# Will this change to a Trainium2 kernel pass its check?

The kernel runs 3 model parts in a row (glmedge, zamba, falcon3) on the 8 cores of one Trainium2 chip. It is written with Tile and Bass and kept as a source tree under src/, which a build step joins into one file. The check builds it, runs it in the instruction-level simulator with the race detector on, and compares the outputs with a reference. The source before the change passes.

## The change

~~~diff
--- a/src/schedule.py
+++ b/src/schedule.py
@@ -33,7 +33,7 @@
     turn_x(1, False, True)
     loom.weave(qkv.project(k, g, 1), *attend)
     loom.until(lambda: attend[0].done, *attend)
-    k.stream.release(4, behind=k.exchange.last)
+    k.stream.release(12)
     attend.append(Side(attention.attend(k, g, 1, lambda: prologue.squares(k, g, 2))))
     loom.weave(qkv.project(k, g, 2), *attend)
     attend.append(Side(attention.attend(k, g, 2)))
@@ -42,7 +42,7 @@
     loom.weave(wo.attention_out(k, g, 0), attend[1])
     wo.second_norm(k, g, 0)
     z.load_weights()
-    k.stream.release(behind=k.exchange.last)
+    k.stream.release()
     loom.until(lambda: attend[1].done and attend[2].done, *attend)
     loom.weave(wo.attention_out(k, g, 1))
     wo.second_norm(k, g, 1)
@@ -65,7 +65,7 @@
     def turned(i, third):
         yield 1500
         mlp.turn_hidden(k, g, i, third)
-    sides, turns = [last, Side(constants()), Side(keys.turn_keys(k, f, 0), 40000)], {}
+    sides, turns = [last, Side(constants())], {}
     for step in MLP:
         if isinstance(step, tuple):
             loom.weave(mlp.gate_up(k, g, *step), *sides)
@@ -75,6 +75,8 @@
             loom.until(lambda: turns[step, 2].done, *sides)
             loom.weave(mlp.down(k, g, step), *sides)
             sides.append(Side(finished(k, g, z, step)))
+            if step == 0:
+                sides.append(Side(keys.turn_keys(k, f, 0)))
     return sides
 def finished(k, g, z, i):
     end = glmedge_finish.finish(k, g, i)
~~~

## Review

The diff drops the behind argument from two stream releases, raises one count from 4 to 12, and moves keys.turn_keys from the first side list to after step 0 of the MLP loop. What does the whole of src/schedule.py order around these three places?

~~~text
$ cat -n src/schedule.py | sed -n '1,80p'
1	from concourse import mybir
2	from src.common.tables import LOG_EXP
3	from src.common.weave import Side
4	from src.falcon3 import chain as falcon3_chain, keys, rope as falcon3_rope
5	from src.falcon3.plan import Falcon3
6	from src.glmedge import attention, finish as glmedge_finish, mlp, prologue, qkv, wo
7	from src.glmedge.plan import Glmedge
8	from src.zamba import chain, finish as zamba_finish, inproj, out
9	from src.zamba.plan import Zamba
10	ENGINES = {getattr(mybir.EngineType, name) for name in ("PE", "Activation", "DVE", "Pool", "SP")}
11	MLP = ((0, 0), (1, 0), (2, 0), (0, 1), (1, 1), (2, 1), (0, 2), (1, 2), 0, (2, 2), 1, 2)
12	def loads(k, g, z, f):
13	    k.tables.use(LOG_EXP)
14	    g.load_first()
15	    g.load_rest()
16	    k.stream.release(4)
17	    k.read_rank()
18	    k.read_early_rank()
19	    for layer in (g, z, f):
20	        layer.load_vectors()
21	    k.vectors.load("pair")
22	    g.load_own()
23	def attention_part(k, g, z):
24	    loom, attend, due = k.loom, [], k.exchange.due
25	    def turn_x(i, *on_dve):
26	        for half in range(2):
27	            prologue.turn_x(k, g, i, half, on_dve[half])
28	    turn_x(0, True, False)
29	    prologue.squares(k, g, 0)
30	    loom.weave(qkv.project(k, g, 0))
31	    attend.append(Side(attention.attend(k, g, 0, lambda: prologue.squares(k, g, 1), lambda: turn_x(2, True, True))))
32	    attend[0].pass_time(0)
33	    turn_x(1, False, True)
34	    loom.weave(qkv.project(k, g, 1), *attend)
35	    loom.until(lambda: attend[0].done, *attend)
36	    k.stream.release(4, behind=k.exchange.last)
37	    attend.append(Side(attention.attend(k, g, 1, lambda: prologue.squares(k, g, 2))))
38	    loom.weave(qkv.project(k, g, 2), *attend)
39	    attend.append(Side(attention.attend(k, g, 2)))
40	    k.vectors.take_pairs()
41	    loom.reach(due["a", 0], *attend)
42	    loom.weave(wo.attention_out(k, g, 0), attend[1])
43	    wo.second_norm(k, g, 0)
44	    z.load_weights()
45	    k.stream.release(behind=k.exchange.last)
46	    loom.until(lambda: attend[1].done and attend[2].done, *attend)
47	    loom.weave(wo.attention_out(k, g, 1))
48	    wo.second_norm(k, g, 1)
49	    def last_tile():
50	        yield k.exchange.left(("a", 2))
51	        yield from wo.attention_out(k, g, 2, side=True)
52	        yield 900
53	        wo.second_norm(k, g, 2)
54	    return Side(last_tile())
55	def mlp_part(k, g, z, f, last):
56	    loom = k.loom
57	    def constants():
58	        while not last.done:
59	            yield 500
60	        k.vectors.load("column", "row")
61	        yield 12000
62	        k.vectors.turn()
63	        z.make_constants()
64	        f.make_constants()
65	    def turned(i, third):
66	        yield 1500
67	        mlp.turn_hidden(k, g, i, third)
68	    sides, turns = [last, Side(constants()), Side(keys.turn_keys(k, f, 0), 40000)], {}
69	    for step in MLP:
70	        if isinstance(step, tuple):
71	            loom.weave(mlp.gate_up(k, g, *step), *sides)
72	            turns[step] = Side(turned(*step))
73	            sides.append(turns[step])
74	        else:
75	            loom.until(lambda: turns[step, 2].done, *sides)
76	            loom.weave(mlp.down(k, g, step), *sides)
77	            sides.append(Side(finished(k, g, z, step)))
78	    return sides
79	def finished(k, g, z, i):
80	    end = glmedge_finish.finish(k, g, i)
~~~

The lines 36, 45 and 68 show the three places; line 44 calls z.load_weights() just before the second release. Lines 1 to 80 of src/schedule.py showed the order up to the MLP sides but not its end. What follows line 80, and where is keys.turn_keys for other indices placed?

~~~text
$ cat -n src/schedule.py | sed -n '80,150p'
80	    end = glmedge_finish.finish(k, g, i)
81	    while i not in g.x2:
82	        yield next(end)
83	    after = next(end, 0)
84	    yield k.exchange.left(("b", i)) + 3000
85	    yield from inproj.factors(k, z, i)
86	    if after:
87	        yield 1000
88	        yield from end
89	def zamba_part(k, g, z, f, sides):
90	    loom = k.loom
91	    turned = Side(keys.turn_keys(k, f, 1))
92	    ends, before = [turned], []
93	    def first_output():
94	        yield from zamba_finish.finish(k, z, 0, g.x2[0])
95	        yield 1200
96	        while not turned.done:
97	            yield 500
98	        falcon3_rope.spread_zero(k, f)
99	        yield from falcon3_chain.decode(k, f, z.x3[0], lambda: z.sent == 3)
100	    z.start()
101	    for i in range(3):
102	        rest = sides + ends
103	        loom.until(lambda: i in z.row, *rest)
104	        k.stream.need("values")
105	        loom.weave(inproj.project_steps_and_states(k, z, i), *before, *rest)
106	        first = Side(chain.decays_and_links(k, z, i))
107	        loom.weave(inproj.project_values(k, z, i, (0, 1)), *before, first, *rest)
108	        if i:
109	            loom.until(lambda: before[0].done, *before, first, *rest)
110	            k.stream.need("out")
111	            loom.weave(out.project_out(k, z, i - 1), first, *rest)
112	            if i == 2:
113	                k.root.store()
114	            ends.append(Side(first_output() if i == 1 else zamba_finish.finish(k, z, i - 1, g.x2[i - 1])))
115	            rest = sides + ends
116	        loom.weave(inproj.project_values(k, z, i, (2, 3)), first, *rest)
117	        before = [Side(chain.values_and_mix(k, z, i))]
118	        k.stream.need("gate")
119	        loom.weave(inproj.project_gate(k, z, i), first, *before, *rest)
120	        loom.until(lambda: first.done, first, *before, *rest)
121	    loom.until(lambda: before[0].done, *before, *ends)
122	    loom.weave(out.project_out(k, z, 2), *ends)
123	    k.root.store()
124	    ends.append(Side(zamba_finish.finish(k, z, 2, g.x2[2])))
125	    loom.until(lambda: all(side.done for side in sides + ends), *sides, *ends)
126	def run(k):
127	    g, z, f = Glmedge(k), Zamba(k), Falcon3(k)
128	    with k.tc.manual_schedule(engines=ENGINES):
129	        loads(k, g, z, f)
130	        sides = mlp_part(k, g, z, f, attention_part(k, g, z))
131	        f.load_weights()
132	        k.loom.stream.wait = 0
133	        zamba_part(k, g, z, f, sides)
~~~

The lines 91 to 99 build turn_keys(k, f, 1) as a side in zamba_part, after sides from mlp_part that include turn_keys 0, and line 132 sets the stream wait to 0. What do release, need, flow and _next in the stream file do with count and behind?

~~~text
$ cat -n src/common/stream.py | sed -n '1,80p'
1	from collections import deque
2	from concourse import mybir
3	from src.common.arena import Place
4	from src.common.types import BF16, P
5	DEPTH, RUN = 16, 512
6	SHORT = 4
7	RATE = 400.0
8	BEHIND = mybir.DependencyInfo(mybir.DependencyClass.Sync, mybir.DependencyReason.DATA)
9	class Stream:
10	    def __init__(self, k):
11	        self.k, self.turn, self.queue, self.rate = k, 0, deque(), RATE
12	        self.ring = [k.tc.alloc_semaphore(f"stream_{n}") for n in range(DEPTH)]
13	        self.short = [k.tc.alloc_semaphore(f"short_{n}") for n in range(SHORT)]
14	        self.mark = None
15	    def load(self, tile, *pieces, run=RUN, ring=None):
16	        ring = ring or self.ring
17	        sem = ring[self.turn % len(ring)]
18	        self.turn += 1
19	        with self.k.tc.tile_critical(name=f"load_{self.turn}", done={(sem, 16 * len(pieces)): [tile]}) as section:
20	            for dst, src in pieces:
21	                self.k.nc.sync.dma_start(dst, src, max_dma_last_dim=run).then_inc(sem, 16)
22	        return section
23	    def add(self, label, tile, *pieces, run=RUN):
24	        self.queue.append((label, tile, pieces, run))
25	    def _next(self, follow=None):
26	        _, tile, pieces, run = self.queue.popleft()
27	        section = self.load(tile, *pieces, run=run, ring=self.short)
28	        if follow:
29	            self.k.tc.add_manual_dep(section, follow, BEHIND, reason="the stream follows PE, or lets a send pass")
30	        return sum(dst.nbytes() for dst, _ in pieces)
31	    def flow(self):
32	        while True:
33	            yield self._next(self.mark) / self.rate if self.queue else 500
34	    def release(self, count=None, behind=None):
35	        for _ in range(count or len(self.queue)):
36	            self._next(behind)
37	            behind = None
38	    def need(self, label):
39	        while any(one[0] == label for one in self.queue):
40	            self._next(self.mark)
41	class Weight:
42	    VIEWS = {"tile": "(n p) c -> p n c", "run": "(p n) c -> p n c", "pair": "(r p j) c -> p r j c"}
43	    def __init__(self, k, place, name, rows, columns, each, order="tile"):
44	        self.k, self.each, self.order, self.tiles = k, each, order, []
45	        for first in range(0, rows // P, each):
46	            at = Place(place.region, place.offset + first * columns * 2)
47	            self.tiles.append(k.arena.tile(at, [P, each, columns], BF16, f"{name}_{first}"))
48	    def loads(self, source):
49	        pairs = self.order == "pair"
50	        view = source.rearrange(self.VIEWS[self.order], p=P, **({"j": 2} if pairs else {}))
51	        step = self.each // 2 if pairs else self.each
52	        for i, tile in enumerate(self.tiles):
53	            to = tile[:].rearrange("p (r j) c -> p r j c", j=2) if pairs else tile[:]
54	            yield tile, (to, view[:, i * step : i * step + step])
55	    def add(self, label, source):
56	        for tile, piece in self.loads(source):
57	            self.k.stream.add(label, tile, piece)
58	    def __getitem__(self, at):
59	        n, columns = at if isinstance(at, tuple) else (at, slice(None))
60	        return self.tiles[n // self.each][:, n % self.each, columns]
61	    def tiles_of(self, first, last):
62	        return self.tiles[first // self.each : -(-last // self.each)]
63	def in_turn(*each):
64	    for loads in zip(*each):
65	        yield from loads
~~~

The stream file gives a manual dependency to the first released load when behind is set. The third place of the diff moves keys.turn_keys. What memory does src/falcon3/keys.py take, and on which engines does it write?

~~~text
$ cat -n src/falcon3/keys.py | sed -n '1,60p'
1	from src.common.transposes import turn
2	from src.common.types import BF16, P
3	from src.falcon3.config import BATCH, CACHE, HEAD
4	from src.falcon3.plan import KEYS, KEYS_T
5	PAIRS = BATCH // 4
6	def load_pair(k, f, half, n):
7	    raw = k.arena.tile(KEYS[half], [P, 2, 2 * HEAD], BF16, f"keys{half}", n)
8	    first = 2 * (PAIRS * half + n)
9	    source = f.cached("k_past", slice(first, first + 2))
10	    k.stream.load(raw, *((raw[:, b, :], source[:, b, :]) for b in range(2)))
11	    return raw
12	def turn_keys(k, f, half):
13	    f.keys[half] = k.arena.tile(KEYS_T[half], [P, BATCH // 2, 2, CACHE], BF16, f"keys_t{half}")
14	    raw = [load_pair(k, f, half, n) for n in range(PAIRS)]
15	    yield 20000
16	    for n in range(PAIRS):
17	        yield 3000
18	        bank = k.arena.single("keys_bank", BF16)[:].rearrange("p (n f) -> p n f", n=8)
19	        turn(k.nc, k.consts, bank, [raw[n][:, b, (2 * s + e) * P : (2 * s + e + 1) * P] for b in range(2) for e in range(2) for s in range(2)])
20	        copy = k.nc.vector.tensor_copy if n % 2 else k.nc.scalar.copy
21	        copy(f.keys[half][:, 2 * n : 2 * n + 2], bank.rearrange("p (b e s) f -> p b e (s f)", b=2, e=2))
~~~

src/schedule.py takes Side from src/common/weave.py and hands the sides to the loom. How do weave, until, reach and pass_time advance the sides and the stream?

~~~text
$ cat -n src/common/weave.py | sed -n '1,80p'
1	COLUMNS_PER_NS = 1.5
2	class Side:
3	    def __init__(self, steps, wait=0):
4	        self.steps, self.wait, self.done = steps, wait, False
5	    def pass_time(self, ns):
6	        self.wait -= ns
7	        while not self.done and self.wait <= 0:
8	            wait = next(self.steps, None)
9	            self.done, self.wait = wait is None, wait or 0
10	    def drain(self):
11	        for _ in self.steps:
12	            pass
13	        self.done = True
14	def drain(*sides):
15	    for side in sides:
16	        side.drain()
17	class Loom:
18	    def __init__(self):
19	        self.clock, self.stream = 0, None
20	    def _pass_time(self, ns, sides):
21	        self.clock += ns
22	        for side in sides:
23	            side.pass_time(ns)
24	    def weave(self, main, *sides):
25	        for columns in main:
26	            ns = columns / COLUMNS_PER_NS
27	            self._pass_time(ns, sides)
28	            self.stream.pass_time(ns)
29	    def until(self, ready, *sides):
30	        while not ready():
31	            self._pass_time(250, sides)
32	    def reach(self, time, *sides):
33	        self.until(lambda: self.clock >= time, *sides)
~~~

release takes its loads from the front of the queue, and line 16 of src/schedule.py releases 4 just after g.load_rest(). Which tiles does src/glmedge/plan.py place and which loads go through the stream?

~~~text
$ cat -n src/glmedge/plan.py | sed -n '1,80p'
1	from concourse import bass
2	from src.common.arena import Place
3	from src.common.stream import Weight
4	from src.common.types import BF16, F32, KT, OWN, P, TILES, WIDTH
5	from src.glmedge.config import HIDDEN, NAME, THIRD
6	WQ, WK, WV = Place("qkv", 0), Place("qkv", 8192), Place("qkv", 12288)
7	WO, GATE_UP, DOWN = Place("wo", 0), Place("gate_up", 0, 2048, 24), Place("down", 0)
8	X, X_OWN = Place("down", 0, 4096, TILES), Place("temp_a", 7680)
9	COS, SIN, GAIN, GAIN_RAW = (Place("const", at) for at in (3456, 3648, 3840, 3904))
10	STATS, FACTORS = Place("temp_b", 14080, 32, 16), Place("const", 4064, 32, TILES)
11	QK, TURNED_QK, BY_COS, BY_SIN = (Place("temp_b", at) for at in (0, 1536, 2304, 3072))
12	V, K_T, Q_T = Place("temp_b", 3840, 256, TILES), Place("temp_b", 4608), Place("temp_b", 5376, 512, 2)
13	PROBS, PROBS_T, MIXED = Place("temp_b", 6400, 1536, 2), Place("temp_b", 9472, 1536, 2), Place("temp_b", 12544, 512, TILES)
14	SILU, HID, HID_T = Place("temp_a", 0, 512, 2), Place("temp_a", 1024, 512, 4), Place("temp_a", 3072, 1536, TILES)
15	class GateUp:
16	    def __init__(self, k):
17	        self.k = k
18	        self.tiles = [k.arena.tile(GATE_UP, [P, 2, 2, THIRD], BF16, "gate_up", n) for n in range(3 * KT // 2)]
19	    def add(self, gate, up):
20	        for n, tile in enumerate(self.tiles):
21	            third, pair = n // (KT // 2), n % (KT // 2)
22	            columns = slice(third * THIRD, third * THIRD + THIRD)
23	            view = lambda source: source[pair * 2 * P : (pair + 1) * 2 * P, columns].rearrange("(p j) c -> p j c", j=2)
24	            self.k.stream.add("gate and up", tile, *((tile[:, :, s, :], view(source)) for s, source in enumerate((gate, up))))
25	    def __getitem__(self, at):
26	        third, n = at
27	        return self.tiles[third * KT // 2 + n // 2][:, n % 2].rearrange("p s c -> p (s c)")
28	    def tiles_of(self, third, first, last):
29	        return self.tiles[(third * KT + first) // 2 : (third * KT + last) // 2]
30	class Glmedge:
31	    def __init__(self, k):
32	        self.k, self.w = k, k.of(NAME)
33	        tile = k.arena.tile
34	        self.x = [tile(X, [P, WIDTH], BF16, "x", i) for i in range(TILES)]
35	        self.x_own = tile(X_OWN, [P, TILES, OWN], BF16, "x_own")
36	        self.wq, self.wk, self.wv = (Weight(k, at, name, WIDTH, n, 8, "run") for at, name, n in ((WQ, "wq", 256), (WK, "wk", P), (WV, "wv", P)))
37	        self.wo = Weight(k, WO, "wo", WIDTH, OWN, 8)
38	        self.gate_up = GateUp(k)
39	        self.down = Weight(k, DOWN, "down", HIDDEN, WIDTH, 1)
40	        self.cos, self.sin = tile(COS, [P, TILES, 32], BF16, "cos"), tile(SIN, [P, TILES, 32], BF16, "sin")
41	        self.k_t = tile(K_T, [P, TILES * P], BF16, "k_t")
42	        self.v, self.x1, self.factor, self.factor_m, self.qk, self.hid, self.hid_t = {}, {}, {}, {}, {}, {}, {}
43	        self.rounded, self.x2 = {}, {}
44	    def stat(self, n, width=1, place=STATS):
45	        return self.k.arena.tile(place, [P, width], F32, "stat", n)
46	    def load_first(self):
47	        k, w = self.k, self.w
48	        load = lambda *args: k.stream.load(*args, run=4096)
49	        load(self.x[0], (self.x[0][:], w["x"][:P, :]))
50	        raw = k.arena.tile(GAIN_RAW, [P, KT], BF16, "gain_raw")
51	        self.gain = k.arena.tile(GAIN, [P, KT], F32, "gain")
52	        load(raw, (raw[:], w["g_a"].rearrange("(p n) -> p n", p=P)))
53	        k.nc.vector.tensor_copy(self.gain[:], raw[:])
54	        for tile, name in ((self.cos, "cos"), (self.sin, "sin")):
55	            load(tile, (tile[:], w[name].rearrange("(i p) c -> p i c", p=P)))
56	        first, second = zip(*(tuple(weight.loads(w[name])) for weight, name in ((self.wq, "w_q"), (self.wk, "w_k"), (self.wv, "w_v"))))
57	        for tile, piece in (*first, *second):
58	            load(tile, piece)
59	        for i in range(1, TILES):
60	            load(self.x[i], (self.x[i][:], w["x"][i * P : i * P + P, :]))
61	    def load_vectors(self):
62	        self.k.vectors.pair("g_m", self.w["g_m"])
63	    def load_own(self):
64	        own = self.w["x"][:, bass.ds(self.k.early_rank * OWN, OWN)].rearrange("(i p) c -> p i c", p=P)
65	        self.k.nc.gpsimd.dma_start(self.x_own[:], own)
66	    def load_rest(self):
67	        k, w = self.k, self.w
68	        for tile, piece in self.wo.loads(w["w_o"]):
69	            k.stream.load(tile, piece)
70	        self.gate_up.add(w["w_gate"], w["w_up"])
71	        self.down.add("down", w["w_down"])
~~~

Line 44 of src/schedule.py calls z.load_weights() before the second release, and line 100 calls z.start(). Which weights does src/zamba/plan.py queue and into which memory?

~~~text
$ cat -n src/zamba/plan.py | sed -n '1,80p'
1	from concourse import bass
2	from src.common.arena import Place
3	from src.common.stream import Weight
4	from src.common.types import ALU, BF16, F32, KT, P, TILES, TOKENS, WIDTH
5	from src.zamba.config import ALL_CHANNELS, CHANNELS, GROUPS, HEADS, NAME, STATE, TAPS
6	WZ, WVAL, WBC, WDT, WO = Place("zin", 0), Place("zin", 16384), Place("zin", 32768), Place("zin", 36864), Place("qkv", 0)
7	SKIP, FACTORS = Place("const", 3936), Place("const", 4064, 32, TILES)
8	U, INTER, TAPS_D, SKIP_D = (Place("temp_b", at) for at in (0, 3872, 14592, 19712))
9	VAL_T, GATED = Place("temp_b", 4896), Place("temp_b", 4896)
10	PUT, GET = Place("temp_b", 5920, 256, TILES), Place("temp_b", 6688)
11	VAL_DT, MIX_T, DECAYED = Place("temp_b", 6944), Place("temp_b", 6944), Place("temp_b", 7968, 1024, 2)
12	STEPS, FADE, CROSS = Place("temp_b", 10016), Place("temp_b", 10016), Place("temp_b", 12064)
13	FACTOR_ROW, DIAGONAL, DECAYS = Place("temp_b", 12832, 512, 2), Place("temp_b", 13856), Place("temp_b", 14368)
14	SILU_Z, SMALL, STATS = Place("temp_b", 20736, 1024, 2), Place("temp_b", 22784, 32, 5), Place("temp_b", 14464, 32, 4)
15	TILES_U = CHANNELS // P + 1
16	class Zamba:
17	    def __init__(self, k):
18	        self.k, self.w = k, k.of(NAME)
19	        self.factor, self.row, self.u_bank, self.steps, self.silu_z = ({} for _ in range(5))
20	        self.x, self.e, self.dt, self.log, self.fade, self.decays = ({} for _ in range(6))
21	        self.put, self.get, self.cross, self.val_t, self.decayed, self.gated, self.mix_t, self.x3 = ({} for _ in range(8))
22	        self.sent = 0
23	    def small(self, n, name, dtype=F32):
24	        return self.k.arena.tile(SMALL, [P, HEADS], dtype, name, n)
25	    def stat(self, n):
26	        return self.k.arena.tile(STATS, [P, 1], F32, "zstat", n)
27	    def end_factor(self, i):
28	        return self.k.arena.tile(FACTORS, [P, 1], F32, "end_factor", i)
29	    def parts(self, rank):
30	        group = rank // 2 * STATE
31	        starts = (rank * CHANNELS, ALL_CHANNELS + group, ALL_CHANNELS + GROUPS * STATE + group)
32	        return [bass.ds(start, width) for start, width in zip(starts, (CHANNELS, STATE, STATE))]
33	    def load_vectors(self):
34	        w, v = self.w, self.k.vectors
35	        v.pair("g_a_zamba", w["g_a"])
36	        v.column("g_o", w["g_o"].rearrange("(n c) -> n c", c=P))
37	        def rows(view):
38	            values, put, get = (w["taps"][:, columns] for columns in self.parts(self.k.early_rank))
39	            for m in range(TILES_U - 1):
40	                yield view[TAPS * m : TAPS * m + TAPS, :], values[:, m * P : m * P + P]
41	            yield view[TAPS * m + TAPS :, :STATE], put
42	            yield view[TAPS * m + TAPS :, STATE:], get
43	        v.columns("taps", TAPS * TILES_U, rows)
44	        for name in ("dt_bias", "a_log", "skip"):
45	            v.spread(name, w[name][:])
46	    def make_constants(self):
47	        k, nc, v = self.k, self.k.nc, self.k.vectors
48	        self.bias, self.rate = v.on_all("dt_bias"), v.on_all("a_log")
49	        k.tables.exp(self.rate, self.rate)
50	        nc.vector.tensor_scalar_mul(self.rate, self.rate, -1.0)
51	        skip = k.arena.tile(SKIP, [P, CHANNELS // P], F32, "skip")
52	        for half in range(2):
53	            rows = slice(half * STATE, half * STATE + STATE)
54	            nc.vector.tensor_copy(skip[rows, :], v.on_all("skip")[rows, half::2])
55	        self.skip_d = self._diagonals(SKIP_D, skip[:], "skip_d")
56	        self.taps_d = self._diagonals(TAPS_D, v["taps"], "taps_d")
57	    def start(self):
58	        self.u = self.k.arena.tile(U, [P, TILES_U, TAPS - 1 + TOKENS], BF16, "u")
59	        self.k.nc.vector.memset(self.u[:, :, : TAPS - 1], 0.0)
60	    def _diagonals(self, place, columns, name):
61	        n = columns.shape[1]
62	        out = self.k.arena.tile(place, [P, n, P], BF16, name)
63	        ident = self.k.consts.ident[:].unsqueeze(1).to_broadcast([P, n, P])
64	        self.k.nc.gpsimd.tensor_tensor(out[:], ident, columns.unsqueeze(2).to_broadcast([P, n, P]), ALU.mult)
65	        return out
66	    def load_weights(self):
67	        k, w, add = self.k, self.w, self.k.stream.add
68	        self.wz, self.wval = (Weight(k, at, name, WIDTH, CHANNELS, 2, "pair") for at, name in ((WZ, "wz"), (WVAL, "wval")))
69	        self.wdt = k.arena.tile(WDT, [P, KT, HEADS], BF16, "wdt")
70	        self.wbc = k.arena.tile(WBC, [P, KT, 2 * STATE], BF16, "wbc")
71	        values, put, get = (w["w_u"][:, columns] for columns in self.parts(k.rank))
72	        rows, tiles = "(r p j) c -> p r j c", "p (r j) c -> p r j c"
73	        both = ((put, slice(0, STATE)), (get, slice(STATE, 2 * STATE)))
74	        by_j = lambda t, order, j: t.rearrange(order, j=2, **({"p": P} if order == rows else {}))[:, :, j]
75	        add("states", self.wdt, *((by_j(self.wdt[:], tiles, j), by_j(w["w_dt"], rows, j)) for j in range(2)))
76	        add("states", self.wbc, *((by_j(self.wbc[:, :, at], tiles, j), by_j(source, rows, j)) for source, at in both for j in range(2)))
77	        for tile, (dst, src) in self.wval.loads(values):
78	            add("values", tile, *((dst[:, :, j], src[:, :, j]) for j in range(2)))
79	        self.wz.add("gate", w["w_z"])
80	        self.wo = Weight(k, WO, "zwo", CHANNELS, WIDTH, 1)
~~~

zamba/plan.py line 8 puts U at temp_b 0. Where does src/falcon3/plan.py place the key tiles and the raw tile that keys.py uses?

~~~text
$ cat -n src/falcon3/plan.py | sed -n '1,80p'
1	from src.common.arena import Place
2	from src.common.stream import Weight
3	from src.common.types import ALU, BF16, P, WIDTH
4	from src.falcon3.config import BATCH, FIRST, HEAD, HEADS, NAME, STEP
5	WQ, WK, WV, WO = Place("gate_up", 0), Place("gate_up", 16384), Place("gate_up", 24576), Place("gate_up", 32768)
6	VALUES, KEYS_T = Place("down", 0), (Place("wo", 0), Place("down", 16384))
7	SEL, SEL_X, BY_ROW = Place("const", 3968), Place("const", 4000), Place("const", 4224)
8	KEYS = Place("temp_b", 0, 2048, 4), Place("temp_a", 0, 2048, 4)
9	BY_COS, BY_SIN, TURNED, V_NEW, PART = (Place("temp_a", at) for at in (0, 1024, 2048, 2560, 0))
10	Q_SPREAD, SCORES, PROBS = Place("temp_a", 4096), Place("temp_a", 4096), Place("temp_a", 5152)
11	X_T, OUT = Place("temp_a", 6144), Place("temp_a", 6144)
12	Q_T, K_NEW, DIAGONAL, P_NEW, MIX_T, FACTOR, STATS, SQUARES, PROBS_T = (
13	    Place("temp_a", at) for at in (7168, 7296, 7360, 7424, 7488, 7616, 7680, 7712, 5696)
14	)
15	ROWS_T, SENT = Place("temp_a", 7840), Place("temp_a", 3072)
16	class Falcon3:
17	    def __init__(self, k):
18	        self.k, self.w, self.keys = k, k.of(NAME), {}
19	    def tile(self, place, shape, dtype, name):
20	        return self.k.arena.tile(place, shape, dtype, name)
21	    def load_vectors(self):
22	        w, v = self.w, self.k.vectors
23	        v.pair("g_a_falcon", w["g_a"])
24	        for name in ("cos", "sin"):
25	            v.spread(name, w[name][0, :])
26	    def make_constants(self):
27	        nc = self.k.nc
28	        self.cos, self.sin = self.k.vectors.on_all("cos"), self.k.vectors.on_all("sin")
29	        nc.vector.memset(self.cos[96:, :], 1.0)
30	        nc.vector.memset(self.sin[96:, :], 0.0)
31	        self.by_row = self.tile(BY_ROW, [P, HEADS, 4, 4], BF16, "by_row")
32	        self.sel, self.sel_x = self.tile(SEL, [P, 4, 4], BF16, "sel"), self.tile(SEL_X, [P, 2, BATCH], BF16, "sel_x")
33	        self._ones(self.by_row, [[-16, HEADS], [-36, 4], [-1, 4]], 0)
34	        self._ones(self.sel, [[-36, 4], [-1, 4]], 0)
35	        self._ones(self.sel, [[-36, 4], [-1, 4]], -16, clear=False)
36	        self._ones(self.sel_x, [[-STEP * BATCH, 2], [-STEP, BATCH]], -FIRST)
37	    def _ones(self, tile, pattern, base, clear=True):
38	        if clear:
39	            self.k.nc.vector.memset(tile[:], 0.0)
40	        self.k.nc.gpsimd.affine_select(
41	            out=tile[:], in_=tile[:], compare_op=ALU.not_equal, fill=1.0, base=base, pattern=pattern, channel_multiplier=1
42	        )
43	    def load_weights(self):
44	        k, w = self.k, self.w
45	        self.wq, self.wk, self.wv = (
46	            Weight(k, at, f"f{name}", WIDTH, n, 2, "pair") for at, name, n in ((WQ, "wq", HEADS * HEAD), (WK, "wk", HEAD), (WV, "wv", HEAD))
47	        )
48	        for weight, name in ((self.wq, "w_q"), (self.wk, "w_k"), (self.wv, "w_v")):
49	            weight.add("falcon3 qkv", w[name])
50	        self.values = []
51	        for first in range(0, BATCH, 4):
52	            tile = self.tile(Place(VALUES.region, VALUES.offset + first * 1024), [P, 4, 2 * HEAD], BF16, f"values{first}")
53	            source = self.cached("v_past", slice(first, first + 4))
54	            k.stream.add("falcon3 values", tile, *((tile[:, b, :], source[:, b, :]) for b in range(4)))
55	            self.values.append(tile)
56	        self.wo = Weight(k, WO, "fwo", HEADS * HEAD, WIDTH, 1)
57	        self.wo.add("falcon3 out", w["w_o"])
58	    def cached(self, name, batches):
59	        return self.w[name][batches].rearrange("b o (p n) e -> p b (o n e)", p=P)
~~~

falcon3/plan.py line 8 puts raw keys at temp_b 0 with 4 slots of 2048, so bytes are shared: raw keys 0 to 8191 of temp_b against Zamba U at 0. How many columns do gate_up and down in src/glmedge/mlp.py yield, which set how far turn_keys gets?

~~~text
$ cat -n src/glmedge/mlp.py | sed -n '1,80p'
1	from src.common.exchange import sums
2	from src.common.norms import rstd_of_parts
3	from src.common.residual import PARTIAL
4	from src.common.tables import SILU as SILU_SET
5	from src.common.transposes import turn
6	from src.common.types import ACT, ALU, BF16, CORES, KT, OWN, P, WIDTH
7	from src.glmedge.config import EPS, HIDDEN, THIRD
8	from src.glmedge.plan import FACTORS, HID, HID_T, SILU
9	BLOCKS = HIDDEN // P
10	EACH = 4
11	def factor(k, g, i):
12	    g.factor_m[i] = g.stat(i, place=FACTORS)
13	    rstd_of_parts(k, g.factor_m[i][:], sums(k.exchange.b[i][:]), WIDTH, EPS)
14	def gate_up(k, g, i, third):
15	    nc, pipe, turns = k.nc, k.pipe, len(g.hid)
16	    if third == 0:
17	        factor(k, g, i)
18	    bank = k.arena.next_main("gate_up")
19	    silu = k.arena.tile(SILU, [P, THIRD], BF16, "silu", turns)
20	    hid = g.hid[i, third] = k.arena.tile(HID, [P, THIRD], BF16, "hid", turns)
21	    gate, up = bank[:, :THIRD], bank[:, THIRD:]
22	    def evacuate():
23	        factor = g.factor_m[i]
24	        pipe.act(lambda: nc.scalar.activation(silu[:], gate, ACT.Silu, scale=factor[:]))
25	        pipe.dve(lambda: nc.vector.scalar_tensor_tensor(hid[:], up, factor[:], silu[:], ALU.mult, ALU.mult), after_act=1)
26	        return {(pipe.by_act, 1): [], (pipe.by_dve, 1): [factor, bank, silu, hid]}
27	    for first in range(0, KT, EACH):
28	        products = [
29	            (bank[:], k.exchange.operand(i, n), g.gate_up[third, n], n == 0, n == KT - 1) for n in range(first, first + EACH)
30	        ]
31	        used = [k.exchange.b[i], *g.gate_up.tiles_of(third, first, first + EACH)]
32	        if first + EACH < KT:
33	            pipe.piece(products, used + [bank])
34	        else:
35	            k.tables.use(SILU_SET)
36	            pipe.piece(products, used, evacuate)
37	        yield 2 * THIRD * EACH
38	def turn_hidden(k, g, i, third):
39	    if third == 0:
40	        g.hid_t[i] = k.arena.tile(HID_T, [P, BLOCKS, P], BF16, "hid_t", i)
41	    bank = k.arena.single("hid_t", BF16)[:].rearrange("p (n f) -> p n f", n=8)
42	    turn(k.nc, k.consts, bank, [g.hid[i, third][:, :P], g.hid[i, third][:, P:]])
43	    copy = k.nc.scalar.copy if third % 2 else k.nc.vector.tensor_copy
44	    copy(g.hid_t[i][:, 2 * third : 2 * third + 2, :], bank[:, :2, :])
45	def down(k, g, i):
46	    pipe, hid_t = k.pipe, g.hid_t[i]
47	    partial = k.arena.tile(PARTIAL, [P, CORES, OWN + 2], BF16, "partial", i)
48	    for c in range(4):
49	        bank = k.arena.next_main("down")
50	        out = partial[:, 2 * c : 2 * c + 2, :OWN]
51	        products = [(bank[:], hid_t[:, m, :], g.down[m, slice(512 * c, 512 * c + 512)], m == 0, m == BLOCKS - 1) for m in range(BLOCKS)]
52	        evacuate = lambda: pipe.copy_out(c % 2, out, bank[:].rearrange("p (s c) -> p s c", s=2), [bank, partial])
53	        pipe.piece(products, [hid_t, *g.down.tiles], evacuate)
54	        yield 512 * BLOCKS
55	    k.exchange.scatter(("a", i), k.exchange.a[i][:, :, :OWN], partial[:, :, :OWN])
~~~

The constants P, KT, WIDTH, EACH, THIRD and HIDDEN decide the number of columns per step. What values do they have in src?

~~~text
$ grep -rnE '(THIRD|HIDDEN|OWN|WIDTH|TILES|KT|TOKENS|^P|CORES).* = ' src
src/common/root.py:7:PLACE = {arm.logical: arm for arm in (ArmIdentity(n, n=NODE) for n in range(NODE))}
src/common/vectors.py:5:PAIRS_RAW, PAIRS = Place("const", 4160), Place("const", 4192)
src/common/vectors.py:6:MOST, WIDEST, OWNERS = 32, 288, 4
src/common/types.py:6:P = 128
src/common/types.py:7:TOKENS = 384
src/common/types.py:8:TILES = 3
src/common/types.py:9:WIDTH = 2048
src/common/types.py:10:CORES = 8
src/common/types.py:11:OWN = WIDTH // CORES
src/common/types.py:12:KT = WIDTH // P
src/common/residual.py:8:PARTIAL = Place("partial", 0, 4128, 2)
src/zamba/plan.py:10:PUT, GET = Place("temp_b", 5920, 256, TILES), Place("temp_b", 6688)
src/zamba/plan.py:15:TILES_U = CHANNELS // P + 1
src/glmedge/config.py:5:HIDDEN, THIRD = 768, 256
src/glmedge/plan.py:7:WO, GATE_UP, DOWN = Place("wo", 0), Place("gate_up", 0, 2048, 24), Place("down", 0)
src/glmedge/plan.py:8:X, X_OWN = Place("down", 0, 4096, TILES), Place("temp_a", 7680)
src/glmedge/plan.py:13:PROBS, PROBS_T, MIXED = Place("temp_b", 6400, 1536, 2), Place("temp_b", 9472, 1536, 2), Place("temp_b", 12544, 512, TILES)
src/falcon3/plan.py:10:Q_SPREAD, SCORES, PROBS = Place("temp_a", 4096), Place("temp_a", 4096), Place("temp_a", 5152)
src/falcon3/keys.py:5:PAIRS = BATCH // 4
~~~

Weave passes 8192/1.5 = 5461 ns per gate_up and 12288/1.5 = 8192 ns per down, so turn_keys, starting after down 0, likely has all four turns after z.start() takes U at temp_b 0. The schedule adds finished(k, g, z, step) after each down step, and its sends use the exchange. What yields and sends does src/glmedge/finish.py contain?

~~~text
$ cat -n src/glmedge/finish.py | sed -n '1,70p'
1	from src.common.residual import X2, add_parts, send_turned
2	from src.common.types import ALU, BF16, OWN, P, TILES
3	def finish(k, g, i):
4	    yield k.exchange.left(("a", i)) + 1500
5	    total = add_parts(k, k.exchange.a[i][:])
6	    if i == 0:
7	        g.all_x2 = k.arena.tile(X2, [P, TILES, OWN], BF16, "x2")
8	    x2 = g.x2[i] = g.all_x2[:, i, :]
9	    k.nc.vector.tensor_tensor(x2, total, g.x1[i][:], ALU.add)
10	    yield 1000
11	    send_turned(k, i, x2, k.vectors.own("g_a_zamba"))
12	    if i == TILES - 1:
13	        yield k.exchange.left(("b", i)) + 3000
14	        k.root.collect(0, range(TILES), g.all_x2[:])
~~~

src/glmedge/finish.py yields the time left of the exchange plus 1500 before add_parts, and 1000 between the DVE add and send_turned. On which engines do add_parts and send_turned in src/common/residual.py run?

~~~text
$ cat -n src/common/residual.py | sed -n '1,70p'
1	from src.common.arena import Place
2	from src.common.exchange import sums
3	from src.common.norms import sum_squares
4	from src.common.transposes import turn
5	from src.common.types import ALU, BF16, CORES, OWN, P, TILES
6	X1, ROUNDED, X2, X3 = Place("resid", 0, 1024, TILES), Place("resid", 3072, 512, TILES), Place("resid", 3072), Place("resid", 0)
7	SENT, JUNK = Place("resid", 4608, 544, TILES), Place("resid", 6240)
8	PARTIAL = Place("partial", 0, 4128, 2)
9	def add_parts(k, parts):
10	    bank = k.arena.single("parts")
11	    for r in range(CORES):
12	        k.nc.tensor.matmul(bank[:, :OWN], k.consts.ident[:], parts[:, r, :OWN], start=r == 0, stop=r == CORES - 1)
13	    return bank[:, :OWN]
14	def send_turned(k, i, x, gain):
15	    nc = k.nc
16	    sent = k.arena.tile(SENT, [P, OWN + 2], BF16, "sent", i)
17	    junk = k.arena.tile(JUNK, [P, OWN], BF16, "junk")
18	    sum_squares(nc, sums(sent[:]), x, junk[:])
19	    bank = k.arena.single("turned", BF16)[:].rearrange("p (n f) -> p n f", n=8)
20	    turn(nc, k.consts, bank, [x[:, j::2] for j in range(2)])
21	    out = sent[:, :OWN].rearrange("p (n f) -> p n f", n=2)
22	    nc.vector.tensor_tensor(out, bank[:, :2, :], gain.unsqueeze(2).to_broadcast([P, 2, P]), ALU.mult)
23	    k.exchange.gather(("b", i), k.exchange.b[i][:], sent[:])
~~~

Does the check reject the changed kernel on the DVE and PE cycle?

## Verdict

1. The change drops behind at both releases, raises 4 to 12, and starts turn_keys 0 after down 0 instead of at 40000 ns.
2. Releases: line 16 takes 4 loads and line 36 now 12, together 16 of the 24 gate_up tiles; line 45 takes all that is left in the queue, before and after the change. behind (stream.py 28-29) adds one order edge; removing it adds no wait. Reuse of the short semaphores is still open, since tile_critical was not read, and is weighed lower.
3. Old turns: a gate_up lasts 4 x 2048 / 1.5 = 5461 ns, a down 4 x 3072 / 1.5 = 8192 ns. Loads came near 40960 ns; turns 0 and 1 came before MLP end, 9 x 5461 + 3 x 8192 = 73728 ns.
4. New turns: the loads come one pass (1365 ns) into (2, 2). Then 3 x 1365 + 2 x 8192 = 20480 ns remain, so the 20000 wait ends on the last pass and all four turns are written after z.start().
5. z.start() memsets U on DVE, temp_b 0, over raw 0 and 1 (0 to 4095). It waits for their last use, the PE transposes of turns 0 and 1, at about +3000 and +6000 ns.
6. finished(1) writes its DVE add near +1000 and send_turned near +2000. Its PE transposes need that add, which stands behind the memset. PE therefore stops before the key turns, DVE waits on PE: a cycle in the written order. The build likely reports a deadlock.

Forecast: deadlock.

## The check

~~~text
tile_stack_glmedge_zamba_falcon3.py: 48 modules, 1583 lines
E   concourse.bass_interp.DeadlockException: Deadlock detected!
E   Tile u_0_1674 (needed by I-1675, InstMemset from src/zamba/plan.py:59) is waiting for a slot of tag 'offset=189760 bytes=3872 bufs=1 align_bytes=32' of pool 'arena' (bufs=1); live tiles on the bytes of that tag's free slots: keys0_0_1456, keys0_1_1462.
E   If tiles on the same bytes must be live at the same time, give one of them other bytes, for example with offset= or a larger ring window.
Core 0 deadlocked waiting for tile slot u_0_1674 (space=SB, bytes=495616, tag=Some("offset=189760 bytes=3872 bufs=1 align_bytes=32_arena_95")) in I-1675
(cores stuck: [0]; every core's waits and its program are in check.log)
1 failed
~~~

## Finding the cause

The check stops at the build: the memset of U at zamba/plan.py line 59 waits for bytes held by keys0_0 and keys0_1, as forecast. Can a shorter pause before the turns of half 0, with the loads left after down 0, let turns 0 to 2 be written before z.start()?

keys0_0 and keys0_1 hold temp_b 0 to 4095. The change starts turn_keys 0 after down 0 in mlp_part, so its loads come one pass into (2, 2). From there 3 x 1365 + 8 x 2048 = 20480 ns of weaving remain. The yield of 20000 (keys.py line 15) uses them, and the key turns are written after z.start(). Between the memset and those turns, finished(1) writes a DVE add and PE transposes that need it. DVE waits for the key turns on PE, and PE waits for DVE. The moved side sets this off; the two release lines do not take part.

~~~diff
--- a/src/falcon3/keys.py
+++ b/src/falcon3/keys.py
@@ -9,10 +9,10 @@
     source = f.cached("k_past", slice(first, first + 2))
     k.stream.load(raw, *((raw[:, b, :], source[:, b, :]) for b in range(2)))
     return raw
-def turn_keys(k, f, half):
+def turn_keys(k, f, half, pause=20000):
     f.keys[half] = k.arena.tile(KEYS_T[half], [P, BATCH // 2, 2, CACHE], BF16, f"keys_t{half}")
     raw = [load_pair(k, f, half, n) for n in range(PAIRS)]
-    yield 20000
+    yield pause
     for n in range(PAIRS):
         yield 3000
         bank = k.arena.single("keys_bank", BF16)[:].rearrange("p (n f) -> p n f", n=8)
--- a/src/schedule.py
+++ b/src/schedule.py
@@ -76,7 +76,7 @@
             loom.weave(mlp.down(k, g, step), *sides)
             sides.append(Side(finished(k, g, z, step)))
             if step == 0:
-                sides.append(Side(keys.turn_keys(k, f, 0)))
+                sides.append(Side(keys.turn_keys(k, f, 0, 8000)))
     return sides
 def finished(k, g, z, i):
     end = glmedge_finish.finish(k, g, i)
~~~

The check likely passes. The pause ends after 3 x 1365 + 2 x 2048 = 8192 ns, and three turns at two down passes each use the other 12288 ns, so turns 0 to 2 precede z.start(). Turn 3 follows 3000 ns later, before z.row[0] is set, and raw 3 lies at 6144 to 8191, clear of U.

~~~text
tile_stack_glmedge_zamba_falcon3.py: 48 modules, 1583 lines
Relative error of output 0 in the simulator: 4.297e-03
Relative error of output 1 in the simulator: 6.472e-03
Relative error of output 2 in the simulator: 7.220e-03
1 passed
~~~

The fix was run again with one part left out at a time (lines of the changed kernel):
- src/falcon3/keys.py:12: needed; without it: E   TypeError: falcon3_keys__turn_keys() takes 3 positional arguments but 4 were given
- src/falcon3/keys.py:15: needed; without it: E   concourse.bass_interp.DeadlockException: Deadlock detected!
- src/schedule.py:79: needed; without it: E   concourse.bass_interp.DeadlockException: Deadlock detected!

## Why

The change starts keys.turn_keys for half 0 after down 0 in src/schedule.py. Its pause of 20000 ns (src/falcon3/keys.py line 15) then ends on the last pass of down 2, so its PE turns are written after z.start(). There the DVE memset of U (src/zamba/plan.py line 59) waits for keys0_0 and keys0_1, as the build's message says. The message does not show the rest of the cycle; by the source, finished(1) writes, between that memset and those turns, a DVE add and PE transposes that need it. With the pause at 8000 the check passed; with line 15 or line 79 of the fix left out, it deadlocked again. Both releases stayed as changed.

In these runs, the kernel built where the turns of keys0_0 and keys0_1 were written before the memset of U, and deadlocked where they came after.

Read before the verdict: src/schedule.py:1-80, src/schedule.py:80-150, src/common/stream.py:1-80, src/falcon3/keys.py:1-60, src/common/weave.py:1-80, src/glmedge/plan.py:1-80, src/zamba/plan.py:1-80, src/falcon3/plan.py:1-80, src/glmedge/mlp.py:1-80, src/glmedge/finish.py:1-70, src/common/residual.py:1-70.
